# Will this change to a Trainium2 kernel pass its check?

The kernel runs 3 model parts in a row (fnetl, yuan, dsdec) on the 8 cores of one Trainium2 chip. It is written with Tile and Bass and kept as a source tree under src/, which a build step joins into one file. The check builds it, runs it in the instruction-level simulator with the race detector on, and compares the outputs with a reference. The source before the change passes.

## The change

~~~diff
--- a/src/common/layout.py
+++ b/src/common/layout.py
@@ -1,19 +1,11 @@
 from src.common.stream import Load
-NAMES = {"": "yuan", "3": "dsdec"}
-EARLY = 3
 def cols(block):
     return slice(128 * block, 128 * block + 128)
-def load(kit, place, name, pieces=1, columns=slice(None)):
+def load(kit, place, name, pieces=1):
     a, src = kit.arena[place], kit.ins[name]
     blocks = src.shape[0] // 128
-    whole, step = src[:, columns].rearrange("(k p) f -> p k f", k=blocks), blocks // pieces
+    whole, step = src[:, :].rearrange("(k p) f -> p k f", k=blocks), blocks // pieces
     return [Load(place, a, a[:, i : i + step, :], whole[:, i : i + step, :]) for i in range(0, blocks, step)]
-def gate_up_loads(kit, layer, early, pieces):
-    columns, half = (slice(0, 128 * EARLY), "A") if early else (slice(128 * EARLY, None), "B")
-    gate = load(kit, f"WG{half}{layer}", f"{NAMES[layer]}_w_gate", pieces, columns)
-    up = load(kit, f"WU{half}{layer}", f"{NAMES[layer]}_w_up", pieces, columns)
-    return [one for pair in zip(gate, up) for one in pair]
-def gate_up(kit, layer, which, k, first, count):
-    half, start = ("A", 0) if first < 128 * EARLY else ("B", 128 * EARLY)
-    return kit.arena[f"{which}{half}{layer}"][:, k, first - start : first - start + count]
+def paired(first, second):
+    return [one for pair in zip(first, second) for one in pair]
 
--- a/src/common/plan.py
+++ b/src/common/plan.py
@@ -60,17 +60,15 @@
     "X1B1": ("W2", 4480, (128, 4, 80), bf),
     "VB": ("W7", 0, (128, 8, 80), bf),
     "Y0T": ("W8", 0, (128, 8, 80), bf),
-    "Y0G": ("B", 8192, (80, 8, 1024), bf),
+    "Y0G": ("C", 0, (80, 8, 1024), bf),
     "SUM0": ("H", 2048, (128, 8, 320), bf),
     "SUM1": ("H", 7168, (128, 8, 320), bf),
     "OUT0": ("OUT", 0, (128, 8, 320), bf),
     "OUT1": ("OUT", 5120, (128, 8, 320), bf),
     "IN0": ("IN", 0, (128, 8, 320), bf),
     "IN1": ("IN", 5120, (128, 8, 320), bf),
-    "WGA": ("A", 0, (128, 16, 384), bf),
-    "WUA": ("A", 12288, (128, 16, 384), bf),
-    "WGB": ("A", 24576, (128, 16, 304), bf),
-    "WUB": ("A", 34304, (128, 16, 304), bf),
+    "WG": ("A", 0, (128, 16, 688), bf),
+    "WU": ("A", 22016, (128, 16, 688), bf),
     "WQ": ("B", 0, (128, 16, 256), bf),
     "WK": ("B", 8192, (128, 16, 256), bf),
     "WV": ("B", 16384, (128, 16, 256), bf),
@@ -105,10 +103,8 @@
     "XM": ("W11", 0, (128, 16, 24), bf),
     "P240": ("W7", 0, (128, 8, 24), bf),
     "P241": ("W7", 384, (128, 8, 24), bf),
-    "WGA3": ("A", 0, (128, 16, 384), bf),
-    "WUA3": ("A", 12288, (128, 16, 384), bf),
-    "WGB3": ("A", 24576, (128, 16, 300), bf),
-    "WUB3": ("A", 34304, (128, 16, 300), bf),
+    "WG3": ("A", 0, (128, 16, 684), bf),
+    "WU3": ("A", 21888, (128, 16, 684), bf),
     "LATT0": ("B", 0, (128, 4, 1024), bf),
     "LATT1": ("B", 8192, (128, 4, 1024), bf),
     "LATT2": ("B", 16384, (128, 4, 1024), bf),
--- a/src/dsdec/loads.py
+++ b/src/dsdec/loads.py
@@ -1,6 +1,6 @@
 from src.common import layout
 from src.common.stream import Load
-from src.dsdec.config import HID, KC, MINE, TILES
+from src.dsdec.config import HID, KC, TILES
 def sequence(kit, b):
     a, ins = kit.arena, kit.ins
     whole = ins["dsdec_lat_past"][b].rearrange("(p t) c -> p t c", t=TILES)
@@ -14,13 +14,13 @@
 def latent(kit, place, name):
     return Load(place, kit.arena[place], kit.arena[place][:], kit.ins[name][:, :, :].rearrange("(k p) h e -> p k (h e)", k=KC))
 def plan(kit):
-    a, ins, out = kit.arena, kit.ins, angles(kit) + sum((sequence(kit, b) for b in range(1, MINE)), [])
+    a, ins, out = kit.arena, kit.ins, angles(kit)
     out += [latent(kit, "WUK", "dsdec_w_uk"), latent(kit, "WUV", "dsdec_w_uv")]
     out += layout.load(kit, "WQ3", "dsdec_w_q") + layout.load(kit, "WKV", "dsdec_w_kv")
     out.append(Load("GCR", a["GCR"], a["GCR"][:, :], ins["dsdec_g_c"][:].unsqueeze(0).to_broadcast([3, 512])))
     src = ins["dsdec_w_o"]
     out += [Load("WO3", a["WO3"], a["WO3"][:, h, :], src[128 * h : 128 * h + 128, :]) for h in range(2)]
-    out += layout.gate_up_loads(kit, "3", True, 2) + layout.gate_up_loads(kit, "3", False, 2)
+    out += layout.paired(layout.load(kit, "WG3", "dsdec_w_gate", 4), layout.load(kit, "WU3", "dsdec_w_up", 4))
     wd, src = a["WDN"], ins["dsdec_w_down"]
     out += [Load("WD3", wd, wd[:, k, :], src[128 * k : 128 * k + 128, :]) for k in range(5)]
     return out + [Load("WD3", wd, wd[: HID - 640, 5, :], src[640:HID, :])]
--- a/src/dsdec/stage_cache.py
+++ b/src/dsdec/stage_cache.py
@@ -3,7 +3,8 @@
 from src.common.layout import cols
 from src.dsdec.config import KC, MINE, TILES
 ALU, BF = mybir.AluOpType, mybir.dt.bfloat16
-def turn_tiles(kit, banks, jobs):
+FED_AFTER = 4
+def turn_tiles(kit, banks, jobs, feed=None):
     nc, a, pe = kit.nc, kit.arena, kit.pe
     left = []
     for n, (dst, tiles, rows) in enumerate(jobs):
@@ -17,11 +18,13 @@
         line, engine = (kit.dve, nc.vector) if n % 2 else (kit.act, nc.scalar)
         copy = nc.vector.tensor_copy if n % 2 else nc.scalar.copy
         pe.hold(engine, pe.tick(ins))
+        if feed and n == FED_AFTER:
+            kit.stream.feed(feed, after=(pe, pe.n))
         left.append((line, line.tick(copy(dst, out))))
 def turn_first(kit):
     a, pe, act, dve = kit.arena, kit.pe, kit.act, kit.dve
     with kit.section("dsdec_turn") as s:
-        turn_tiles(kit, range(7), sequence_jobs(kit, 0))
+        turn_tiles(kit, range(7), sequence_jobs(kit, 0), feed=18)
         s.last()
         s.ends(pe, *a.get("LAT0", "ROT0", "CB"))
         s.ends(act, *a.get("LATT0", "ROTT0"))
@@ -30,7 +33,6 @@
 def run(kit):
     nc, a, pe, act, dve = kit.nc, kit.arena, kit.pe, kit.act, kit.dve
     with kit.section("dsdec_prepare") as s:
-        kit.stream.feed(12.3, after=(kit.pool, kit.pool.tick(nc.gpsimd.nop())))
         nc.vector.memset(a["QP"][:], 0.0)
         turn = nc.vector.tensor_scalar_mul(a["M3"][:64, 64:128], a["CB"][:64, TURN_D : TURN_D + 64], a["TURN3"][:64, 1:2])
         dve.tick(turn)
@@ -38,7 +40,7 @@
         m3, cos = a["M3"][:64, 0:64], a["TURN3"][:64, 0:1]
         dve.tick(nc.vector.scalar_tensor_tensor(m3, a["CB"][:64, IDENT : IDENT + 64], cos, a["M3"][:64, 64:128], ALU.mult, ALU.add))
         jobs = [(a["WUKT"][:, h, :], [a["WUK"][:, k, 128 * h : 128 * h + 128] for k in range(KC)], 128) for h in range(2)]
-        turn_tiles(kit, range(8), sum((sequence_jobs(kit, b) for b in range(1, MINE)), jobs))
+        turn_tiles(kit, range(8), sum((sequence_jobs(kit, b) for b in range(1, MINE)), jobs), feed=10.8)
         s.last()
         s.ends(pe, *a.get("WUK", "LAT1", "ROT1", "LAT2", "ROT2", "CB"))
         s.ends(act, *a.get("WUKT", "LATT1", "ROTT1", "LATT2", "ROTT2"))
--- a/src/dsdec/stage_ffn.py
+++ b/src/dsdec/stage_ffn.py
@@ -1,6 +1,6 @@
 from concourse import mybir
 from src.common import norm
-from src.common.layout import cols, gate_up
+from src.common.layout import cols
 from src.dsdec import small_norm
 from src.dsdec.config import B, FT, KD
 ACTF, MULT = mybir.ActivationFunctionType, mybir.AluOpType.mult
@@ -21,11 +21,10 @@
         tail, full = FT[5][1], []
         for m, (first, count) in enumerate(FT):
             at = 64 if count == tail else 0
-            outs = (gates[m // 3][:count, m % 3, :], "WG"), (ups[m // 3][at : at + count, m % 3, :], "WU")
+            outs = (gates[m // 3][:count, m % 3, :], "WG3"), (ups[m // 3][at : at + count, m % 3, :], "WU3")
             for k in range(KD):
-                for out, which in outs:
-                    w = gate_up(kit, "3", which, k, first, count)
-                    ins = nc.tensor.matmul(out, w, a["H3T"][:, k, :], start=k == 0, stop=k == KD - 1)
+                for out, name in outs:
+                    ins = nc.tensor.matmul(out, a[name][:, k, first : first + count], a["H3T"][:, k, :], start=k == 0, stop=k == KD - 1)
             if m == 0:
                 known, rate = small_norm.rate(kit, x4, a.bank(5, B))
                 nc.scalar.preload_act_table(ACTF.Silu)
@@ -60,7 +59,7 @@
             line.tick(copy(a[f"FS{part}"][:], out))
             s.ends(line, a[f"FS{part}"])
         s.last()
-        s.ends(pe, *a.get("X3T", "GO", "CB", "SQ3", "ONES_B", "WGA3", "WUA3", "WGB3", "WUB3", "HID3", "WDN"))
+        s.ends(pe, *a.get("X3T", "GO", "CB", "SQ3", "ONES_B", "WG3", "WU3", "HID3", "WDN"))
         s.ends(act, *a.get("SQ3", "LNR", "EPS", "SG3", "GT3"))
         s.ends(dve, *a.get("X4", "H3T", "LNR", "VECB", "SG3", "GT3", "HID3"))
         s.ends_all(pe, act, dve)
--- a/src/fnetl/stage_norm.py
+++ b/src/fnetl/stage_norm.py
@@ -9,7 +9,6 @@
         residual = [a["X1R"][:, 4 * h : 4 * h + 4, :].rearrange("p m t -> p (m t)") for h in range(2)]
         for part in range(2):
             fold.start(kit, part, residual[part])
-        kit.warm(s, 3, 3.6)
         full = [fold.receive(kit, s, part, part) for part in range(2)]
         sums = [a.bank(6, 80), a.bank(7, 80)]
         count, rate = norm.centered(kit, full, [a.bank(0, 320), a.bank(1, 320)], sums, vec(kit, "fnetl_g_b0"))
--- a/src/schedule.py
+++ b/src/schedule.py
@@ -43,16 +43,17 @@
 def yuan(kit):
     nc, a, exchange, send = kit.nc, kit.arena, kit.exchange, kit.exchange.send
     send(gather(flat(a["ZR"]), a["GZ"][:]), gather(a["LNZ"][:, 40:80], a["RATEZ"][:]))
-    stage_attention.run(kit)
+    with exchange.over(a["Y0G"], rooted=True):
+        stage_attention.run(kit)
+        send(to_root(a["Y0R"][:80, :], a["Y0G"][:], lambda r: a["Y0G"][:, r, :]))
     with exchange.over(*a.get("SUM0", "SUM1", "IN0", "IN1", "RATE")):
         scatter_parts(kit)
         yuan_norm.run(kit)
         exchange.start(*halves(kit, "H2T"), gather(a["LNR"][:, 80:120], a["RATE"][:]))
         stage_cache.turn_first(kit)
         exchange.arrive(block=True)
+    store(kit, kit.outs[0][:, :], a["Y0G"][:], nc.gpsimd)
     yuan_ffn.run(kit)
-    send(to_root(a["Y0R"][:80, :], a["Y0G"][:], lambda r: a["Y0G"][:, r, :]))
-    store(kit, kit.outs[0][:, :], a["Y0G"][:], nc.gpsimd)
     last_rows = [gather(flat(a[f"P24{part}"]), a[f"GX{part}"][:]) for part in range(2)]
     rows = [scatter(a[f"OUT{part}"][:], a[f"IN{part}"][:]) for part in range(2)]
     send(*(x for pair in zip(last_rows, rows) for x in pair))
--- a/src/yuan/attend.py
+++ b/src/yuan/attend.py
@@ -128,7 +128,8 @@
     turned = heads[1].turned_leave(full, dve, nc.vector)
     pe.hold(nc.scalar, mixed)
     act.hold(nc.tensor, act.tick(nc.scalar.copy(a["MIX"][:, 0, :], a.bank(MIXED[0], T))))
-    kit.stream.hold(nc.tensor, "WO")
+    pe.hold(nc.gpsimd, mixed)
+    kit.pool.tick(nc.gpsimd.nop())
     for m in range(AHEAD // 2):
         output(0, m)
     dve.hold(nc.tensor, turned)
--- a/src/yuan/loads.py
+++ b/src/yuan/loads.py
@@ -13,7 +13,8 @@
     for place, name in (("WK", "yuan_w_k"), ("WQ", "yuan_w_q"), ("WV", "yuan_w_v")):
         out += layout.load(kit, place, name)
     out += angles(kit) + layout.load(kit, "WO", "yuan_w_o")
-    out += layout.gate_up_loads(kit, "", True, 2) + dsdec_loads.sequence(kit, 0) + layout.gate_up_loads(kit, "", False, 2)
+    out += layout.paired(layout.load(kit, "WG", "yuan_w_gate", 4), layout.load(kit, "WU", "yuan_w_up", 4))
+    out += sum((dsdec_loads.sequence(kit, b) for b in range(3)), [])
     wd, src = kit.arena["WDN"], kit.ins["yuan_w_down"]
     out += [Load("WDN", wd, wd[:, k, :], src[128 * k : 128 * k + 128, :]) for k in range(5)]
     return out + [Load("WDN", wd, wd[at : at + HID - 640, 5, :], src[640:HID, :]) for at in (0, 64)]
--- a/src/yuan/prepare.py
+++ b/src/yuan/prepare.py
@@ -22,6 +22,8 @@
 def turn_angles(kit, banks):
     nc, a, pe, dve = kit.nc, kit.arena, kit.pe, kit.dve
     with kit.section("yuan_angles") as s:
+        kit.warm(s, 7, 3.6)
+        kit.stream.feed(19, after=(pe, pe.n))
         turned = []
         for c, bank in enumerate(banks):
             out = a.bank(bank, 320)
--- a/src/yuan/stage_ffn.py
+++ b/src/yuan/stage_ffn.py
@@ -1,6 +1,6 @@
 from concourse import mybir
 from src.common import evacuate, norm
-from src.common.layout import EARLY, cols, gate_up
+from src.common.layout import cols
 from src.yuan.config import FT, KD, LATE, ROWS, T
 SILU, MULT = mybir.ActivationFunctionType.Silu, mybir.AluOpType.mult
 BANKS = ((0, 1), (2, 3), (4, 5), (6, 7))
@@ -17,21 +17,19 @@
         def products(m, part):
             first, count = FT[m]
             for k in range(KD // 2):
-                for out, which in zip(outputs(m), ("WG", "WU")):
+                for out, name in zip(outputs(m), ("WG", "WU")):
                     ins = nc.tensor.matmul(
-                        out, gate_up(kit, "", which, KD // 2 * part + k, first, count), parts[part][:, :, k, :],
+                        out, a[name][:, KD // 2 * part + k, first : first + count], parts[part][:, :, k, :],
                         start=part == 0 and k == 0, stop=part == 1 and k == KD // 2 - 1,
                     )
             return ins
-        kit.stream.feed(until="WO3", after=(kit.pool, kit.pool.tick(nc.gpsimd.nop())))
-        for m in range(EARLY):
-            products(m, 0)
+        for m in range(4):
+            ins = products(m, 0)
+            if m == 0:
+                kit.stream.feed(until="WO3", after=(pe, pe.tick(ins)))
         for m, (first, count) in enumerate(FT):
             if m >= 4:
                 dve.hold(nc.tensor, made[m - 4])
-            if m == EARLY:
-                kit.stream.hold(nc.tensor, "WGB", "WUB")
-            if m >= EARLY:
                 products(m, 0)
             full = pe.tick(products(m, 1))
             (gate, up), scaled, gated = outputs(m), a["GT"][:count, m % 2], a["SG"][:count, m % 2, :]
@@ -47,7 +45,8 @@
             made.append(dve.tick(nc.vector.tensor_tensor(a["HID"][:count, m, :], gated, scaled[:, 1, :], MULT)))
         s.ends(act, a["GT"])
         s.ends(dve, *a.get("GT", "RATE"))
-        s.ends(pe, *a.get("IN0", "IN1", "WGA", "WUA", "WGB", "WUB"))
+        s.ends(pe, *a.get("IN0", "IN1", "WG", "WU"))
+        kit.stream.feed(10.8, after=(pe, full))
         nc.scalar.preload_act_table_set(norm.TABLES)
         def product(blocks, outs):
             for m, out in zip(blocks, outs):
~~~

## Review

Nothing has been read yet besides the change itself, which moves Y0G to region C, merges the gate and up halves, and reorders the stream feeds. Which tiles share regions A, B and C by offset, and who else lies where Y0G now goes?

~~~text
$ cat -n src/common/plan.py | sed -n '1,80p'
1	from concourse import mybir
2	bf, f32 = mybir.dt.bfloat16, mybir.dt.float32
3	REGIONS = {
4	    "K": 7552,
5	    "A": 44032,
6	    "B": 32768,
7	    "C": 24576,
8	    "D": 16384,
9	    "F": 27648,
10	    "H": 12288,
11	    "OUT": 10240,
12	    "IN": 10240,
13	    "W1": 2560,
14	    "W2": 6144,
15	    "W6": 4864,
16	    "W7": 1280,
17	    "W8": 1280,
18	    "W9": 1664,
19	    "W11": 4096,
20	    "W12": 768,
21	    "W13": 2304,
22	}
23	PLACES = {
24	    "CB": ("K", 0, (128, 640), bf),
25	    "ONES_B": ("K", 1280, (128, 128), bf),
26	    "IDF": ("K", 1536, (128, 128), f32),
27	    "VECB": ("K", 2048, (128, 108), bf),
28	    "YGA": ("K", 2272, (128, 16), f32),
29	    "EPS": ("K", 2336, (128, 1), f32),
30	    "TURN3": ("K", 2368, (128, 2), bf),
31	    "COS2": ("K", 2400, (128, 320), bf),
32	    "SIN2": ("K", 3040, (128, 320), bf),
33	    "M3": ("K", 3680, (128, 128), bf),
34	    "STAT": ("K", 4064, (128, 64), f32),
35	    "LNR": ("K", 4320, (128, 160), f32),
36	    "GCR": ("K", 4960, (3, 512), bf),
37	    "QP": ("K", 5984, (128, 5, 3, 32), bf),
38	    "MASK": ("K", 7488, (128, 1), f32),
39	    "ZERO": ("K", 6976, (128, 256), bf),
40	    "X": ("A", 0, (128, 5, 1024), bf),
41	    "CD": ("A", 10240, (128, 8, 1024), bf),
42	    "SD": ("A", 26624, (128, 8, 1024), bf),
43	    "CT": ("C", 0, (128, 2, 640), bf),
44	    "X1R": ("C", 0, (128, 8, 80), f32),
45	    "CTT": ("C", 2560, (128, 5, 160), bf),
46	    "PT": ("C", 4160, (128, 8, 2, 80), bf),
47	    "XO": ("C", 6720, (128, 1024), bf),
48	    "TABF": ("C", 8768, (128, 512), f32),
49	    "VECR": ("C", 10816, (128, 128), bf),
50	    "CSN": ("C", 11584, (80, 2, 4, 64), bf),
51	    "Y0R": ("W11", 2048, (128, 1024), bf),
52	    "H1": ("C", 15360, (128, 4, 640), bf),
53	    "WU1": ("D", 0, (128, 8, 512), bf),
54	    "WD1": ("D", 8192, (128, 4, 1024), bf),
55	    "FOLD": ("H", 0, (128, 4, 256), bf),
56	    "VS": ("W1", 0, (128, 8, 80), f32),
57	    "CV": ("W2", 0, (128, 8, 80), f32),
58	    "SQ": ("W2", 2560, (128, 8, 80), bf),
59	    "X1B0": ("W2", 3840, (128, 4, 80), bf),
60	    "X1B1": ("W2", 4480, (128, 4, 80), bf),
61	    "VB": ("W7", 0, (128, 8, 80), bf),
62	    "Y0T": ("W8", 0, (128, 8, 80), bf),
63	    "Y0G": ("B", 8192, (80, 8, 1024), bf),
64	    "SUM0": ("H", 2048, (128, 8, 320), bf),
65	    "SUM1": ("H", 7168, (128, 8, 320), bf),
66	    "OUT0": ("OUT", 0, (128, 8, 320), bf),
67	    "OUT1": ("OUT", 5120, (128, 8, 320), bf),
68	    "IN0": ("IN", 0, (128, 8, 320), bf),
69	    "IN1": ("IN", 5120, (128, 8, 320), bf),
70	    "WGA": ("A", 0, (128, 16, 384), bf),
71	    "WUA": ("A", 12288, (128, 16, 384), bf),
72	    "WGB": ("A", 24576, (128, 16, 304), bf),
73	    "WUB": ("A", 34304, (128, 16, 304), bf),
74	    "WQ": ("B", 0, (128, 16, 256), bf),
75	    "WK": ("B", 8192, (128, 16, 256), bf),
76	    "WV": ("B", 16384, (128, 16, 256), bf),
77	    "WO": ("B", 24576, (128, 2, 2048), bf),
78	    "WDN": ("C", 0, (128, 6, 2048), bf),
79	    "ZR": ("W12", 0, (128, 8, 40), bf),
80	    "LNZ": ("K", 4960, (128, 80), f32),
~~~

The change moves feeds and deletes holds, and src/common/stream.py is the file behind kit.stream.feed and kit.stream.hold. How does feed choose its loads, and what does it wait on?

~~~text
$ cat -n src/common/stream.py | sed -n '1,50p'
1	from collections import namedtuple
2	RING = 12
3	Load = namedtuple("Load", "key target dst src")
4	Ticket = namedtuple("Ticket", "section sem value")
5	def kilobytes(load):
6	    return load.dst.free_nbytes() / 1024
7	class Stream:
8	    def __init__(self, tc):
9	        self.nc = tc.nc
10	        self.sems = [tc.alloc_semaphore(f"stream_{i}") for i in range(RING)]
11	        self.counts = [0] * RING
12	        self.turn = 0
13	        self.section = None
14	        self.pending, self.tickets = [], {}
15	        self.side, self.side_count = tc.alloc_semaphore("stream_side"), 0
16	    def enter(self, section):
17	        self.section, self.counts, self.side_count = section, [0] * RING, 0
18	    def plan(self, *lists):
19	        for loads in lists:
20	            self.pending += loads
21	    def feed(self, size=None, *, until=None, after=None):
22	        if after:
23	            after[0].hold(self.nc.sync, after[1])
24	        if until:
25	            size = sum(map(kilobytes, self.pending[: 1 + max(i for i, x in enumerate(self.pending) if x.key == until)]))
26	        while self.pending and size >= kilobytes(self.pending[0]) - 0.01:
27	            load = self.pending.pop(0)
28	            size -= kilobytes(load)
29	            self.start(load)
30	    def aside(self, engine, loads):
31	        for load in loads:
32	            engine.dma_start(load.dst, load.src).then_inc(self.side, 16)
33	        self.side_count += 16 * len(loads)
34	        for load in loads:
35	            self.section.at(self.side, self.side_count, (load.target,))
36	            self.tickets[load.key] = [Ticket(self.section, self.side, self.side_count)]
37	    def start(self, load):
38	        engine = self.nc.sync
39	        i = self.turn % RING
40	        self.turn += 1
41	        if self.counts[i]:
42	            engine.wait_ge(self.sems[i], self.counts[i])
43	        engine.dma_start(load.dst, load.src).then_inc(self.sems[i], 16)
44	        self.counts[i] += 16
45	        self.section.at(self.sems[i], self.counts[i], (load.target,))
46	        self.tickets.setdefault(load.key, []).append(Ticket(self.section, self.sems[i], self.counts[i]))
47	    def hold(self, engine, *keys):
48	        for ticket in (t for key in keys for t in self.tickets[key]):
49	            if ticket.section is self.section:
50	                engine.wait_ge(ticket.sem, ticket.value)
~~~

In src/schedule.py the change moves the send of Y0R and the store of Y0G. In which order do the stages, sends and stores run?

~~~text
$ cat -n src/schedule.py | sed -n '1,80p'
1	from concourse import mybir
2	from src.common.exchange import gather, scatter, scatter_rows, scatter_tokens, to_root
3	from src.common.kit import Kit
4	from src.dsdec import config as dsdec_config
5	from src.dsdec import loads as dsdec_loads
6	from src.dsdec import stage_attend, stage_cache, stage_enter, stage_out, stage_queries
7	from src.dsdec import stage_ffn as dsdec_ffn
8	from src.dsdec import stage_finish as dsdec_finish
9	from src.fnetl import config as fnetl_config
10	from src.fnetl import loads as fnetl_loads
11	from src.fnetl import stage_ffn, stage_norm, stage_rows
12	from src.yuan import config as yuan_config
13	from src.yuan import loads as yuan_loads
14	from src.yuan import prepare, stage_attention, stage_finish
15	from src.yuan import stage_ffn as yuan_ffn
16	from src.yuan import stage_norm as yuan_norm
17	def spec():
18	    return {**fnetl_config.SPEC, **yuan_config.SPEC, **dsdec_config.SPEC}
19	def flat(t):
20	    return t[:].rearrange("p m t -> p (m t)")
21	def run(tc, ins, outs):
22	    kit = Kit(tc, ins, outs)
23	    kit.stream.plan(fnetl_loads.plan(kit), yuan_loads.plan(kit), dsdec_loads.plan(kit))
24	    fnetl(kit)
25	    yuan(kit)
26	    dsdec(kit)
27	    assert not kit.stream.pending, kit.stream.pending[0].key
28	def halves(kit, name):
29	    return (gather(flat(kit.arena[f"{name}{part}"]), kit.arena[f"IN{part}"][:]) for part in range(2))
30	def scatter_parts(kit):
31	    kit.exchange.send(*(scatter(kit.arena[f"OUT{part}"][:], kit.arena[f"SUM{part}"][:]) for part in range(2)))
32	def store(kit, out, rows, engine):
33	    out = out.rearrange("(r p) f -> p r f", r=8)
34	    for _ in kit.exchange.on_root([engine.engine]):
35	        engine.dma_start(out, rows)
36	def fnetl(kit):
37	    stage_rows.run(kit, kit.nc.scalar.partition_id())
38	    kit.exchange.send(*halves(kit, "X1B"))
39	    stage_ffn.run(kit)
40	    scatter_parts(kit)
41	    prepare.turn_angles(kit, (4, 5))
42	    stage_norm.run(kit)
43	def yuan(kit):
44	    nc, a, exchange, send = kit.nc, kit.arena, kit.exchange, kit.exchange.send
45	    send(gather(flat(a["ZR"]), a["GZ"][:]), gather(a["LNZ"][:, 40:80], a["RATEZ"][:]))
46	    stage_attention.run(kit)
47	    with exchange.over(*a.get("SUM0", "SUM1", "IN0", "IN1", "RATE")):
48	        scatter_parts(kit)
49	        yuan_norm.run(kit)
50	        exchange.start(*halves(kit, "H2T"), gather(a["LNR"][:, 80:120], a["RATE"][:]))
51	        stage_cache.turn_first(kit)
52	        exchange.arrive(block=True)
53	    yuan_ffn.run(kit)
54	    send(to_root(a["Y0R"][:80, :], a["Y0G"][:], lambda r: a["Y0G"][:, r, :]))
55	    store(kit, kit.outs[0][:, :], a["Y0G"][:], nc.gpsimd)
56	    last_rows = [gather(flat(a[f"P24{part}"]), a[f"GX{part}"][:]) for part in range(2)]
57	    rows = [scatter(a[f"OUT{part}"][:], a[f"IN{part}"][:]) for part in range(2)]
58	    send(*(x for pair in zip(last_rows, rows) for x in pair))
59	def dsdec(kit):
60	    nc, a, send = kit.nc, kit.arena, kit.exchange.send
61	    stage_cache.run(kit)
62	    stage_enter.run(kit)
63	    stage_queries.run(kit)
64	    send(scatter_tokens(a["QS"][:], a["GQ"][:]))
65	    stage_finish.run(kit, 0)
66	    rows = [to_root(a[f"Y1R{h}"][:40, :], a[f"Y1G{h}"][:], lambda r, h=h: a[f"Y1G{h}"][:, r, :]) for h in range(2)]
67	    contexts = [scatter_rows(a["CTX"][32 * b : 32 * b + 16, :], a["GC"][8 * b : 8 * b + 8]) for b in range(3)]
68	    with kit.exchange.over(a["Y1G0"], *(part.dst for part in contexts)):
69	        send(rows[0])
70	        stage_attend.run(kit)
71	        store(kit, kit.outs[1][:, :1024], a["Y1G0"][:], nc.sync)
72	        send(*contexts)
73	    stage_finish.run(kit, 1)
74	    stage_out.run(kit)
75	    send(gather(flat(a["OS"]), a["GO"][:]), rows[1])
76	    store(kit, kit.outs[1][:, 1024:], a["Y1G1"][:], nc.sync)
77	    dsdec_ffn.run(kit)
78	    send(*(to_root(flat(a[f"FS{part}"]), a[f"IN{part}"][:], lambda r, part=part: a[f"IN{part}"][:, r, 0:192]) for part in range(2)))
79	    dsdec_finish.run(kit)
80	    for part in range(2):
~~~

The change adds kit.warm and feed(19) to turn_angles, which the schedule calls with banks 4 and 5. What else runs in that section and on which banks?

~~~text
$ cat -n src/yuan/prepare.py | sed -n '1,38p'
1	from concourse import mybir
2	from src.common.constants import vec
3	from src.yuan.config import KZ
4	ALU = mybir.AluOpType
5	RING = 4
6	class FoldHalves:
7	    def __init__(self, kit, places):
8	        self.kit, self.todo, self.added = kit, [(place, k) for place in places for k in range(KZ)], []
9	    def steps(self, count):
10	        kit, nc = self.kit, self.kit.nc
11	        for _ in range(min(count, len(self.todo))):
12	            (place, k), n = self.todo.pop(0), len(self.added)
13	            w, high = kit.arena[place], kit.arena["FOLD"][:, n % RING, :]
14	            if k == 0:
15	                kit.stream.hold(nc.scalar, place)
16	            if n >= RING:
17	                kit.dve.hold(nc.scalar, self.added[n - RING])
18	            scale = kit.arena["YGA"][:, k + KZ : k + KZ + 1]
19	            kit.act.hold(nc.vector, kit.act.tick(nc.scalar.mul(high, w[:, k + KZ, :], scale)))
20	            gain = vec(kit, "yuan_g_a")[:, k : k + 1]
21	            self.added.append(kit.dve.tick(nc.vector.scalar_tensor_tensor(w[:, k, :], w[:, k, :], gain, high, ALU.mult, ALU.add)))
22	def turn_angles(kit, banks):
23	    nc, a, pe, dve = kit.nc, kit.arena, kit.pe, kit.dve
24	    with kit.section("yuan_angles") as s:
25	        turned = []
26	        for c, bank in enumerate(banks):
27	            out = a.bank(bank, 320)
28	            for i in range(4):
29	                for half in (slice(0, 64), slice(64, 128)):
30	                    ins = nc.tensor.matmul(out[half, 80 * i : 80 * i + 80], a["CSN"][:, c, i, :], a["CB"][:80, :80], start=True, stop=True)
31	            turned.append((out, pe.tick(ins)))
32	        for (out, count), place in zip(turned, a.get("COS2", "SIN2")):
33	            pe.hold(nc.vector, count)
34	            dve.tick(nc.vector.tensor_copy(place[:], out))
35	        s.last()
36	        s.ends(pe, *a.get("CSN", "CB"))
37	        s.ends(dve, *a.get("COS2", "SIN2"))
38	        s.ends_all(pe, dve)
~~~

In attend.py the change deletes the hold of the tensor engine for WO, and Stream.hold waits only for tickets of the current section. Which section loads WO, and what else could cover its read?

~~~text
$ cat -n src/yuan/attend.py | sed -n '60,138p'
60	                block = a["P"][:rows, self.head, i, TT[j][0] : TT[j][0] + cols]
61	                ins = nc.tensor.transpose(flat[:cols, at : at + rows], block, a["CB"][:rows, :rows])
62	        return kit.pe.tick(ins)
63	    def turned_leave(self, full, line, engine):
64	        kit, a = self.kit, self.kit.arena
65	        copy = kit.nc.scalar.copy if line is kit.act else kit.nc.vector.tensor_copy
66	        flat = a.bank(TURNED[self.head], 600, dtype=mybir.dt.bfloat16)
67	        kit.pe.hold(engine, full)
68	        for j, (first, rows) in enumerate(TT):
69	            ins = copy(a["PTT"][:rows, self.head, j, : T - first], flat[:rows, STARTS[j] : STARTS[j] + T - first])
70	        return line.tick(ins)
71	    def mix(self):
72	        a, out = self.kit.arena, self.kit.arena.bank(MIXED[self.head], T)
73	        for j, (first, rows) in enumerate(TT):
74	            v = a["V"][:rows, j, 128 * self.head : 128 * self.head + 128]
75	            ins = self.kit.nc.tensor.matmul(out[:, first:], v, a["PTT"][:rows, self.head, j, : T - first], start=j == 0, stop=j == 2)
76	        return self.kit.pe.tick(ins)
77	def run(kit, s, output):
78	    nc, a, pe, act, dve = kit.nc, kit.arena, kit.pe, kit.act, kit.dve
79	    kit.stream.feed(until="ROT0", after=(kit.pool, kit.pool.tick(nc.gpsimd.nop())))
80	    p, heads = Projection(kit, s), [Head(kit, 0), Head(kit, 1)]
81	    for j in range(4):
82	        p.raw(j)
83	    s.ends(pe, *a.get("GZ", "WK", "WQ"))
84	    p.scale_tables()
85	    p.product(0)
86	    p.product(1)
87	    p.rates(4)
88	    p.turn(0)
89	    p.turn(1)
90	    p.turn_leaves(0, act)
91	    p.turn_leaves(1, act)
92	    p.product(2)
93	    p.product(3)
94	    p.turn(2)
95	    p.turn_leaves(2, act)
96	    dve.hold(nc.tensor, p.by_block)
97	    act.hold(nc.tensor, p.rates_out)
98	    p.values(0)
99	    p.values_leave(0, act)
100	    act.hold(nc.tensor, p.turned[1][1])
101	    dve.hold(nc.tensor, p.products[2])
102	    heads[0].score()
103	    heads[0].maxima()
104	    p.turn(3)
105	    p.turn_leaves(3, dve)
106	    heads[0].exponentials()
107	    act.hold(nc.tensor, p.values_out[0][1])
108	    p.values(1)
109	    p.values_leave(1, act)
110	    act.hold(nc.tensor, p.turned[2][1])
111	    dve.hold(nc.tensor, p.turned[3][1])
112	    heads[1].score()
113	    heads[1].maxima()
114	    heads[1].exponentials()
115	    p.values(2)
116	    s.ends(pe, *a.get("GZC", "WV"))
117	    heads[0].normalise()
118	    p.values_leave(2, dve)
119	    act.hold(nc.tensor, heads[0].raised[0])
120	    full = heads[0].turn()
121	    turned = heads[0].turned_leave(full, act, nc.scalar)
122	    heads[1].normalise()
123	    for line, count in p.values_out:
124	        line.hold(nc.tensor, count)
125	    act.hold(nc.tensor, turned)
126	    mixed = heads[0].mix()
127	    full = heads[1].turn()
128	    turned = heads[1].turned_leave(full, dve, nc.vector)
129	    pe.hold(nc.scalar, mixed)
130	    act.hold(nc.tensor, act.tick(nc.scalar.copy(a["MIX"][:, 0, :], a.bank(MIXED[0], T))))
131	    kit.stream.hold(nc.tensor, "WO")
132	    for m in range(AHEAD // 2):
133	        output(0, m)
134	    dve.hold(nc.tensor, turned)
135	    pe.hold(nc.scalar, heads[1].mix())
136	    for m in range(AHEAD // 2, AHEAD):
137	        output(0, m)
138	    return act.tick(nc.scalar.copy(a["MIX"][:, 1, :], a.bank(MIXED[1], T)))
~~~

The stream starts loads in plan order by kilobytes, so each feed's place and size decides what it covers. In which order are WK, WQ, WV, the angles and WO queued?

~~~text
$ cat -n src/yuan/loads.py | sed -n '1,19p'
1	from src.common import layout
2	from src.common.stream import Load
3	from src.dsdec import loads as dsdec_loads
4	from src.yuan.config import HID
5	def angles(kit):
6	    csn = kit.arena["CSN"]
7	    return [
8	        Load("CSN", csn, csn[:, c], kit.ins[name][:, :].rearrange("(i p) e -> p i e", i=4))
9	        for c, name in enumerate(("yuan_cos", "yuan_sin"))
10	    ]
11	def plan(kit):
12	    out = []
13	    for place, name in (("WK", "yuan_w_k"), ("WQ", "yuan_w_q"), ("WV", "yuan_w_v")):
14	        out += layout.load(kit, place, name)
15	    out += angles(kit) + layout.load(kit, "WO", "yuan_w_o")
16	    out += layout.gate_up_loads(kit, "", True, 2) + dsdec_loads.sequence(kit, 0) + layout.gate_up_loads(kit, "", False, 2)
17	    wd, src = kit.arena["WDN"], kit.ins["yuan_w_down"]
18	    out += [Load("WDN", wd, wd[:, k, :], src[128 * k : 128 * k + 128, :]) for k in range(5)]
19	    return out + [Load("WDN", wd, wd[at : at + HID - 640, 5, :], src[640:HID, :]) for at in (0, 64)]
~~~

The change also alters yuan/stage_ffn.py, where WG3 pieces are now fed after the count full. Which reads of WG and WU precede that count, which banks do the products use, and where is WDN held?

~~~text
$ cat -n src/yuan/stage_ffn.py | sed -n '1,79p'
1	from concourse import mybir
2	from src.common import evacuate, norm
3	from src.common.layout import EARLY, cols, gate_up
4	from src.yuan.config import FT, KD, LATE, ROWS, T
5	SILU, MULT = mybir.ActivationFunctionType.Silu, mybir.AluOpType.mult
6	BANKS = ((0, 1), (2, 3), (4, 5), (6, 7))
7	SHORT = FT[-1][1]
8	def run(kit):
9	    nc, a, pe, act, dve = kit.nc, kit.arena, kit.pe, kit.act, kit.dve
10	    with kit.section("yuan_ffn") as s:
11	        parts = [a[f"IN{part}"][:].rearrange("p r (k t) -> p r k t", k=KD // 2) for part in range(2)]
12	        made = []
13	        def outputs(m):
14	            count, up_from = FT[m][1], 64 if FT[m][1] <= 64 else 0
15	            gate, up = (a.bank(bank, T) for bank in BANKS[m % 4])
16	            return gate[:count, :], up[up_from : up_from + count, :]
17	        def products(m, part):
18	            first, count = FT[m]
19	            for k in range(KD // 2):
20	                for out, which in zip(outputs(m), ("WG", "WU")):
21	                    ins = nc.tensor.matmul(
22	                        out, gate_up(kit, "", which, KD // 2 * part + k, first, count), parts[part][:, :, k, :],
23	                        start=part == 0 and k == 0, stop=part == 1 and k == KD // 2 - 1,
24	                    )
25	            return ins
26	        kit.stream.feed(until="WO3", after=(kit.pool, kit.pool.tick(nc.gpsimd.nop())))
27	        for m in range(EARLY):
28	            products(m, 0)
29	        for m, (first, count) in enumerate(FT):
30	            if m >= 4:
31	                dve.hold(nc.tensor, made[m - 4])
32	            if m == EARLY:
33	                kit.stream.hold(nc.tensor, "WGB", "WUB")
34	            if m >= EARLY:
35	                products(m, 0)
36	            full = pe.tick(products(m, 1))
37	            (gate, up), scaled, gated = outputs(m), a["GT"][:count, m % 2], a["SG"][:count, m % 2, :]
38	            pe.hold(nc.vector, full)
39	            rate = a["RATE"][:count].rearrange("p r t -> p (r t)")
40	            over = dve.tick(nc.vector.tensor_tensor(scaled[:, 0, :], gate, rate, MULT))
41	            dve.tick(nc.vector.tensor_tensor(scaled[:, 1, :], up, rate, MULT))
42	            dve.hold(nc.scalar, over)
43	            act.hold(nc.vector, act.tick(nc.scalar.activation(gated, scaled[:, 0, :], SILU)))
44	            dve.chain()
45	            if m == len(FT) - 1:
46	                nc.vector.tensor_tensor(a["HID"][64 : 64 + count, m, :], gated, scaled[:, 1, :], MULT)
47	            made.append(dve.tick(nc.vector.tensor_tensor(a["HID"][:count, m, :], gated, scaled[:, 1, :], MULT)))
48	        s.ends(act, a["GT"])
49	        s.ends(dve, *a.get("GT", "RATE"))
50	        s.ends(pe, *a.get("IN0", "IN1", "WGA", "WUA", "WGB", "WUB"))
51	        nc.scalar.preload_act_table_set(norm.TABLES)
52	        def product(blocks, outs):
53	            for m, out in zip(blocks, outs):
54	                for k in range(len(FT) - 1):
55	                    if m == 0:
56	                        dve.hold(nc.tensor, made[k])
57	                    nc.tensor.matmul(out, a["WDN"][:, k, cols(m)], a["HID"][:, k, :], start=k == 0, stop=False)
58	            if blocks[0] == 0:
59	                dve.hold(nc.tensor, made[-1])
60	            for half, m, out in zip((slice(0, SHORT), slice(64, 64 + SHORT)), blocks, outs):
61	                nc.tensor.matmul(out, a["WDN"][half, len(FT) - 1, cols(m)], a["HID"][half, len(FT) - 1, :], start=False, stop=False)
62	            return [
63	                nc.tensor.matmul(out[:, T - 24 :], a["CB"][:, :128], a["XM"][:, m, :], start=False, stop=True)
64	                for m, out in zip(blocks, outs)
65	            ]
66	        def last_rows(part):
67	            act.hold(nc.vector)
68	            dve.chain()
69	            late = a[f"OUT{part}"][:, 7, :].rearrange("p (m t) -> p m t", m=8)[:, :, LATE:]
70	            dve.tick(nc.vector.tensor_copy(a[f"P24{part}"][:], late))
71	            s.ends(dve, a[f"P24{part}"])
72	        dve.hold(nc.tensor, made[2])
73	        kit.stream.hold(nc.tensor, "WDN")
74	        evacuate.by_receiver(kit, s, KD, (4, 5, 6, 7, 0, 1, 2, 3), product, per_part=8, tokens=ROWS, after_part=last_rows)
75	        s.last()
76	        s.ends(pe, *a.get("HID", "WDN", "XM", "CB"))
77	        s.ends(act, a["SG"])
78	        s.ends(dve, *a.get("SG", "HID"))
79	        s.ends_all(pe, act, dve)
~~~

The read of yuan/stage_ffn.py closed one point: all gate/up products precede the last full. Who accesses X, CD, SD, XO, X1R, CSN, H1, CT, CTT, PT, TABF or VECR, now under the earlier loads or Y0G?

~~~text
$ grep -rnE '"(X|CD|SD|XO|X1R|CSN|H1|CT|CTT|PT|TABF|VECR)"' src
src/common/constants.py:37:    return Load("IDF", a["IDF"], a["IDF"][:], table[:, 0:128]), Load("TABF", a["TABF"], a["TABF"][:], table[:, 128:640])
src/common/constants.py:39:    ins, rows, loads = kit.ins, kit.arena["VECR"], []
src/common/constants.py:41:        loads.append(Load("VECR", rows, rows[at : at + blocks, :], ins[name][:].rearrange("(r w) -> r w", w=128)))
src/common/constants.py:53:    kit.stream.hold(nc.tensor, "VECR")
src/common/constants.py:55:    pe.hold(nc.vector, pe.tick(nc.tensor.transpose(turned, a["VECR"][:ROWS, :], a["CB"][:ROWS, :ROWS])))
src/common/constants.py:60:    kit.dve.tick(kit.nc.vector.tensor_copy(kit.arena["CB"][:, 128:640], kit.arena["TABF"][:]))
src/common/plan.py:40:    "X": ("A", 0, (128, 5, 1024), bf),
src/common/plan.py:41:    "CD": ("A", 10240, (128, 8, 1024), bf),
src/common/plan.py:42:    "SD": ("A", 26624, (128, 8, 1024), bf),
src/common/plan.py:43:    "CT": ("C", 0, (128, 2, 640), bf),
src/common/plan.py:44:    "X1R": ("C", 0, (128, 8, 80), f32),
src/common/plan.py:45:    "CTT": ("C", 2560, (128, 5, 160), bf),
src/common/plan.py:46:    "PT": ("C", 4160, (128, 8, 2, 80), bf),
src/common/plan.py:47:    "XO": ("C", 6720, (128, 1024), bf),
src/common/plan.py:48:    "TABF": ("C", 8768, (128, 512), f32),
src/common/plan.py:49:    "VECR": ("C", 10816, (128, 128), bf),
src/common/plan.py:50:    "CSN": ("C", 11584, (80, 2, 4, 64), bf),
src/common/plan.py:52:    "H1": ("C", 15360, (128, 4, 640), bf),
src/fnetl/stage_rows.py:13:        constants.start_vectors(kit, nc.scalar, [Load("XO", a["XO"], a["XO"][:ROWS, :], own), mask])
src/fnetl/stage_rows.py:28:        s.ends(pe, *a.get("CB", "CT", "CTT", "X", "XO", "CD", "SD", "PT", "VECR", "VB", "SQ", "ONES_B"))
src/fnetl/stage_rows.py:29:        s.ends(act, *a.get("PT", "VB", "VS", "CV", "SQ", "LNR", "EPS"))
src/fnetl/stage_rows.py:30:        s.ends(dve, *a.get("IDF", "CB", "VECB", "YGA", "ONES_B", "EPS", "ZERO", "CTT", "PT", "VB", "VS", "CV", "LNR"))
src/fnetl/stage_ffn.py:15:    pool.tick(nc.gpsimd.tensor_tensor(a["X1R"][:], a["CV"][:], rate, ALU.mult))
src/fnetl/stage_ffn.py:17:    pool.tick(nc.gpsimd.tensor_tensor(a["X1R"][:], a["X1R"][:], norm.along(both, ROWS), ALU.add))
src/fnetl/stage_ffn.py:44:                    ins = nc.scalar.activation(a["H1"][:, m, HALF * h : HALF * h + HALF], a.bank(2 * m + h, HALF), GELU, bias=bias[:, m : m + 1])
src/fnetl/stage_ffn.py:61:                    a.bank(bank, HALF), a["WD1"][:, k, cols(m)], a["H1"][:, k, HALF * h : HALF * h + HALF],
src/fnetl/stage_ffn.py:80:        s.ends(pool, a["X1R"])
src/fnetl/stage_ffn.py:83:        s.ends(dve, *a.get("TABF", "CB"))
src/fnetl/stage_ffn.py:86:        kit.stream.feed(until="CSN", after=(pe, 3))
src/fnetl/stage_ffn.py:96:        s.ends(pe, *a.get("H1", "WD1", "VECB"))
src/fnetl/stage_ffn.py:97:        s.ends(act, *a.get("H1", "STAT", "WK", "WQ", "WV", "FOLD", "YGA"))
src/fnetl/dft.py:8:    ident, ctt, pt = a["CB"], a["CTT"], a["PT"]
src/fnetl/dft.py:15:            ins = nc.tensor.transpose(turned[:, at : at + 80], a["CT"][:80, c, 128 * i : 128 * i + 128], ident[:80, :80])
src/fnetl/dft.py:26:                a.bank(bank, 160, at=at), a["X"][:, i, cols(m)], ctt[:, i, :],
src/fnetl/dft.py:47:    hold(nc.tensor, "XO")
src/fnetl/dft.py:50:            value(m), a["XO"][:80, cols(m)], ident[:80, :80], start=m % 4 == 0, stop=False, skip_group_check=True
src/fnetl/dft.py:56:        for c, place in enumerate(("CD", "SD")):
src/fnetl/loads.py:7:    out = [identity] + [Load(f"CT{c}", a["CT"], a["CT"][:80, c, :], ins[name][:, :]) for c, name in enumerate(("fnetl_cos_t", "fnetl_sin_t"))]
src/fnetl/loads.py:11:        out.append(Load(f"X{i}", a["X"], a["X"][:, i : i + n, :], rows))
src/fnetl/loads.py:13:        for place, name in (("CD", "fnetl_cos_d"), ("SD", "fnetl_sin_d")):
(46 lines in all)
~~~

The feed until CSN stops short of WO, so WO now falls in yuan_angles (8 KB, plus two gate/up pieces of 5.375 KB, within 19). The change also removes the warm in fnetl/stage_norm.py. What does that section read?

~~~text
$ cat -n src/fnetl/stage_norm.py | sed -n '1,31p'
1	from concourse import mybir
2	from src.common import fold, norm
3	from src.common.constants import vec
4	from src.fnetl.config import KD, ROWS
5	from src.yuan import enter
6	def run(kit):
7	    nc, a, pe, act, dve = kit.nc, kit.arena, kit.pe, kit.act, kit.dve
8	    with kit.section("fnetl_norm") as s:
9	        residual = [a["X1R"][:, 4 * h : 4 * h + 4, :].rearrange("p m t -> p (m t)") for h in range(2)]
10	        for part in range(2):
11	            fold.start(kit, part, residual[part])
12	        kit.warm(s, 3, 3.6)
13	        full = [fold.receive(kit, s, part, part) for part in range(2)]
14	        sums = [a.bank(6, 80), a.bank(7, 80)]
15	        count, rate = norm.centered(kit, full, [a.bank(0, 320), a.bank(1, 320)], sums, vec(kit, "fnetl_g_b0"))
16	        act.hold(nc.vector, count)
17	        dve.chain()
18	        enter.run(kit, s, rate, a.bank(2, 40))
19	        [made] = enter.scaled(kit, rate, 0, enter.rows(a["Y0T"][:], 0))
20	        dve.hold(nc.tensor, made)
21	        rows = a.bank(3, 1024, rows=ROWS, dtype=mybir.dt.bfloat16)
22	        for m in range(KD):
23	            ins = nc.tensor.transpose(rows[:, 128 * m : 128 * m + 128], a["Y0T"][:, m, :], a["CB"][:, :128])
24	        pe.hold(nc.scalar, pe.tick(ins))
25	        act.tick(nc.scalar.copy(a["Y0R"][:ROWS, :], rows))
26	        s.ends(act, a["Y0R"])
27	        s.last()
28	        s.ends(pe, *a.get("CB", "IDF", "X1R", "VB", "SQ", "SQ2", "ONES_B", "Y0T"))
29	        s.ends(act, *a.get("VB", "VS", "CV", "SQ", "LNR", "Y0T", "EPS", "SQ2"))
30	        s.ends(dve, *a.get("VB", "VS", "CV", "LNR", "Y0T", "VECB"))
31	        s.ends_all(pe, act, dve)
~~~

The results closed the C readers (X1R last in fnetl_norm, CSN in yuan_angles) and the A readers. The new sync waits on the PE line remain open. What do the pages say of done= and of clearing section semaphores?

~~~text
$ grep -rnE 'done=|tile_critical.*(sem|clear|reset|drain)|(clear|reset)[a-z]* .*(section|critical)' docs
(library or docs, not printed)
~~~

The grep pointed to lines 118 to 171 of programming-models/02-tile.md for done= and the values counted from the section's entry. What do those lines say of waits within a body, such as the new sync waits on PE?

~~~text
$ cat -n docs/trainium-docs/programming-models/02-tile.md | sed -n '116,174p'
(library or docs, not printed)
~~~

The page says that with done= the count a listed semaphore has at a section's entry is added to the body's own waits on it, that a body instruction waits for earlier work on its tensors, and that placed aliases are ordered at the edges; this closes the sync waits and WO. Does the changed kernel pass the check?

## Verdict

1. The change merges the gate and up halves, feeds loads earlier, moves Y0G to C 0..16384, and sends Y0R after attention.
2. Region C: X1R is last read in fnetl_norm, CSN in yuan_angles, and both list their ends before the collective opens. The store of Y0G is traced before yuan_ffn, whose WDN load is an alias; Tile orders aliases at section edges (02-tile.md 153-154).
3. WO: 8 + 2 × 5.375 = 18.75 KB fits feed(19), so WO belongs to yuan_angles. The deleted hold would emit no wait (stream.py 49); Tile adds it.
4. Region A: X, CD and SD end in stage_rows.py 28. WG3 and WU3 pieces (2 × 5.34 = 10.69 KB) start after full, behind every gate and up product. WU3 at 21888 crosses into WG, which ends at 22016; the same count covers it.
5. Sync waits on PE: with done=, the count a listed semaphore has at entry is added to the body's own waits on it (02-tile.md 157).
6. Collectives: Y0G closes before the SUM0 collective opens.
7. The heaviest risk, Y0G against WDN and the earlier C tenants, comes out ordered.

Forecast: passes.

## The check

~~~text
tile_stack_fnetl_yuan_dsdec.py: 41 modules, 1882 lines
Relative error of output 0 in the simulator: 2.731e-03
Relative error of output 1 in the simulator: 6.054e-03
Relative error of output 2 in the simulator: 7.227e-03
1 passed
~~~

## What the pass rests on

The verdict run passed with relative errors 2.731e-03, 6.054e-03 and 7.227e-03. The change's clearest in-body ordering is the feed of WG3 and WU3 behind full in yuan/stage_ffn.py. How do the feed and the reads of WG and WU stand in the changed file?

~~~text
$ cat -n src/yuan/stage_ffn.py | sed -n '17,52p'
17	        def products(m, part):
18	            first, count = FT[m]
19	            for k in range(KD // 2):
20	                for out, name in zip(outputs(m), ("WG", "WU")):
21	                    ins = nc.tensor.matmul(
22	                        out, a[name][:, KD // 2 * part + k, first : first + count], parts[part][:, :, k, :],
23	                        start=part == 0 and k == 0, stop=part == 1 and k == KD // 2 - 1,
24	                    )
25	            return ins
26	        for m in range(4):
27	            ins = products(m, 0)
28	            if m == 0:
29	                kit.stream.feed(until="WO3", after=(pe, pe.tick(ins)))
30	        for m, (first, count) in enumerate(FT):
31	            if m >= 4:
32	                dve.hold(nc.tensor, made[m - 4])
33	                products(m, 0)
34	            full = pe.tick(products(m, 1))
35	            (gate, up), scaled, gated = outputs(m), a["GT"][:count, m % 2], a["SG"][:count, m % 2, :]
36	            pe.hold(nc.vector, full)
37	            rate = a["RATE"][:count].rearrange("p r t -> p (r t)")
38	            over = dve.tick(nc.vector.tensor_tensor(scaled[:, 0, :], gate, rate, MULT))
39	            dve.tick(nc.vector.tensor_tensor(scaled[:, 1, :], up, rate, MULT))
40	            dve.hold(nc.scalar, over)
41	            act.hold(nc.vector, act.tick(nc.scalar.activation(gated, scaled[:, 0, :], SILU)))
42	            dve.chain()
43	            if m == len(FT) - 1:
44	                nc.vector.tensor_tensor(a["HID"][64 : 64 + count, m, :], gated, scaled[:, 1, :], MULT)
45	            made.append(dve.tick(nc.vector.tensor_tensor(a["HID"][:count, m, :], gated, scaled[:, 1, :], MULT)))
46	        s.ends(act, a["GT"])
47	        s.ends(dve, *a.get("GT", "RATE"))
48	        s.ends(pe, *a.get("IN0", "IN1", "WG", "WU"))
49	        kit.stream.feed(10.8, after=(pe, full))
50	        nc.scalar.preload_act_table_set(norm.TABLES)
51	        def product(blocks, outs):
52	            for m, out in zip(blocks, outs):
~~~

The passing run printed no race message. Whether a missing wait shows as a race depends on how the detector judges order. Which lines of lib/concourse define RaceCondition and its clocks?

~~~text
$ grep -rnE 'RaceCondition|vector.clock|race_detect' lib/concourse/bass_interp.py
(library or docs, not printed)
~~~

The changed file has the feed of 10.8 behind full at line 49, and the grep pointed to concourse.race_detector, imported at line 129 of bass_interp.py. Does that module judge two accesses by recorded waits or by simulated time?

~~~text
$ grep -rnE 'happens.before|clock|overlap.*(time|interval)|class .*(Race|Error)' lib/concourse/race_detector.py
(library or docs, not printed)
~~~

The lines show a clock whose components are pairs of core and id, so order is likely judged by recorded waits; the rest lies in Rust. Line 49 of src/yuan/stage_ffn.py holds the wait on full. Does the race detector report the WG3 or WU3 loads against the reads of WG and WU once that wait alone is gone?

In src/yuan/stage_ffn.py line 49 the sync engine waits for the PE count full before it loads the first pieces of WG3 and WU3 into region A, where WG and WU are still read by the gate and up matmuls. Tile adds no waits between the instructions of one tile_critical body, so this wait alone separates the two. Without it sync has only the PE count of line 29, which follows the first half-product, and the DMA writes are unordered against the matmuls after it; the race detector should report this.

~~~diff
--- a/src/yuan/stage_ffn.py
+++ b/src/yuan/stage_ffn.py
@@ -46,7 +46,7 @@
         s.ends(act, a["GT"])
         s.ends(dve, *a.get("GT", "RATE"))
         s.ends(pe, *a.get("IN0", "IN1", "WG", "WU"))
-        kit.stream.feed(10.8, after=(pe, full))
+        kit.stream.feed(10.8)
         nc.scalar.preload_act_table_set(norm.TABLES)
         def product(blocks, outs):
             for m, out in zip(blocks, outs):
~~~

Data race: the race detector raises RaceCondition in the simulator for a DMA write of WG3 or WU3 in region A against a PE matmul reading WG or WU in yuan_ffn. The build itself still succeeds.

~~~text
tile_stack_fnetl_yuan_dsdec.py: 41 modules, 1882 lines
E   concourse.bass_interp.WorkerRaceCondition: Worker process crashed during simulation: 1 (exit code 1), 2 (exit code 1), 3 (exit code 1), 4 (exit code 1), 5 (exit code 1), 6 (exit code 1), 7 (exit code 1), 8 (exit code 1)
E   Worker 1 raised bass_rust.RaceCondition: Single-core race (core 0)
E   WRITE(timed_kernel/WG3_123) without proper synchronization with prior op READ(timed_kernel/WG_107) which is PE instruction #727, but this WRITE is only synchronized with PE instructions through #726. The current op is SDMA packets on HWDGE queue of SP (qSPDynamicHW) engines 0,1,2,3,4,5,6,7,8,9,10,11,12,13,14,15 (#60 on engine 0).
E   Prior Instruction I-1847 :  PE Matmult out=[dt.float32@bank2_set:[[512, 128], [1, 320]]] in=[dt.bfloat16@timed_kernel/IN0_486_set:[[2560, 128], [320, 8], [1, 40]], dt.bfloat16@timed_kernel/WG_107_set+128:[[11008, 128], [1, 128]]] start_tensor_calc=True stop_tensor_calc=False tile_size=(128, 128) tile_position=(0, 0)  layer=timed_kernel
E   Current Instruction I-2078 :  SP DMACopy wait:S[stream_0]>=80 out=[dt.bfloat16@timed_kernel/WG3_123_set:[[10944, 128], [684, 4], [1, 684]]] in=[dt.bfloat16@dsdec_w_gate_set:[[684, 128], [87552, 4], [1, 684]]] queue=qSPDynamicHW mode=Copy oob_is_err=True cce_op=AluOpType.bypass single_packet=False ant_dge_precooked=True  update:S[stream_0]+=16 layer=timed_kernel
E   Prior READ AP: PhysicalAccessPattern(ap=[[11008, 128], [1, 128]], offset=128, dtype=dt.bfloat16, dynamic_ap_info=None, memref='timed_kernel/WG_107', memsetref='timed_kernel/WG_107_set', shape_register=None, bass_ap=None)
E   Current WRITE AP: PhysicalAccessPattern(ap=[[10944, 128], [684, 4], [1, 684]], offset=0, dtype=dt.bfloat16, dynamic_ap_info=None, memref='timed_kernel/WG3_123', memsetref='timed_kernel/WG3_123_set', shape_register=None, bass_ap=None)
E   Shadow view of prior READ:47
E   Shadow view of current WRITE:1284
E   Prior Instruction Traceback:
E     File "test_sim_stack_fnetl_yuan_dsdec.py", line 1161, in test_tile_stack_fnetl_yuan_dsdec
E       _rtest()
E     File "test_sim_stack_fnetl_yuan_dsdec.py", line 867, in test_tile_stack_fnetl_yuan_dsdec
E       _ret = tile_stack_fnetl_yuan_dsdec_kernel(tc, ins, outs)
E     File "src/main.py:5, in tile_stack_fnetl_yuan_dsdec_kernel
E       schedule__run(tc, ins, outs)
E     File "src/schedule.py:25, in schedule__run
E       schedule__yuan(kit)
E     File "src/schedule.py:56, in schedule__yuan
E       yuan_stage_ffn__run(kit)
E     File "src/yuan/stage_ffn.py:27, in yuan_stage_ffn__run
E       ins = products(m, 0)
E     File "src/yuan/stage_ffn.py:21, in products
E       ins = nc.tensor.matmul(
E   Current Instruction Traceback:
E     File "test_sim_stack_fnetl_yuan_dsdec.py", line 1161, in test_tile_stack_fnetl_yuan_dsdec
E       _rtest()
E     File "test_sim_stack_fnetl_yuan_dsdec.py", line 867, in test_tile_stack_fnetl_yuan_dsdec
E       _ret = tile_stack_fnetl_yuan_dsdec_kernel(tc, ins, outs)
E     File "src/main.py:5, in tile_stack_fnetl_yuan_dsdec_kernel
E       schedule__run(tc, ins, outs)
E     File "src/schedule.py:25, in schedule__run
E       schedule__yuan(kit)
E     File "src/schedule.py:56, in schedule__yuan
E       yuan_stage_ffn__run(kit)
E     File "src/yuan/stage_ffn.py:49, in yuan_stage_ffn__run
E       kit.stream.feed(10.8)
E     File "src/common/stream.py:29, in feed
E       self.start(load)
E     File "src/common/stream.py:43, in start
E       engine.dma_start(load.dst, load.src).then_inc(self.sems[i], 16)
E   caused by RuntimeError: in instruction I-2078: OpDebugInfo(OpDebugInfoData { op_name: None, tensorizer_id: None, filename: Some("tile_stack_fnetl_yuan_dsdec.py"), lineno: Some(357), bass_funcname: Some("common_stream__Stream.start"), kernel_name: Some("test_tile_stack_fnetl_yuan_dsdec:timed_kernel"), 
E   (The other workers' errors are in this exception's `raised`, and on stderr.)
1 failed
~~~

## Why

In src/common/plan.py the change places WG3 and WU3 in region A over bytes of WG and WU. In the changed src/yuan/stage_ffn.py, line 49 makes the sync engine wait for the PE count full, taken after the last gate and up products, before the first pieces of both load. The changed kernel passed; with that wait alone removed, worker 1 raised RaceCondition: the write of WG3 was synchronized with PE instructions through #726, while matmul #727 read WG. The runs do not isolate WU3, the move of Y0G, the dropped WO hold or the collective order. In these runs the first load of WG3 over WG held behind the count of the last products and raced without it; in the source before the change, which passed too, the first load of WGA3 stood in a later section, dsdec_prepare.

Read before the verdict: src/common/plan.py:1-80, src/common/stream.py:1-50, src/schedule.py:1-80, src/yuan/prepare.py:1-38, src/yuan/attend.py:60-138, src/yuan/loads.py:1-19, src/yuan/stage_ffn.py:1-79, src/fnetl/stage_norm.py:1-31, docs/trainium-docs/programming-models/02-tile.md:116-174.
